# Will this change to a Trainium2 kernel pass its check?

The kernel runs 3 model parts in a row (internlm, longf, tinymoe) on the 8 cores of one Trainium2 chip. It is written with Tile and Bass and kept as a source tree under src/, which a build step joins into one file. The check builds it, runs it in the instruction-level simulator with the race detector on, and compares the outputs with a reference. The source before the change passes.

## The change

~~~diff
--- a/src/common/exchange.py
+++ b/src/common/exchange.py
@@ -9,18 +9,13 @@
         self.used += 1
         got = self.handle.remote_dma_broadcast_einops(out, src, remote_sem=sem, **pattern)
         self.handle.wait_inc(sem, got, acquire=[out])
-    def to_first(self, whole, landing, src):
+    def to_first(self, wholes, pairs):
         sem = self.handle.sems[self.used]
         self.used += 1
-        self.sent.append((sem, first.send(self.tc, self.handle, sem, landing, src), whole))
+        self.sent.append((sem, first.send(self.tc, self.handle, sem, pairs), wholes))
+        return self.sent[-1]
     def collect(self, store):
         first.collect(self.tc, self.handle, self.sent, store)
-    def gather_from(self, senders, out, src, pattern, landing):
-        sems = self.handle.sems[self.used : self.used + 2]
-        self.used += 2
-        got, gained = first.gather_from(self.tc, self.handle, senders, sems, out, src, pattern, landing)
-        self.handle.wait_inc(sems[0], got, acquire=[out[:, :senders]])
-        return sems[1], gained, out[:, senders:]
     def gather(self, out, src, pattern, **sizes):
         self._send(out, src, repeat=pattern, sizes=sizes)
     def scatter(self, out, src, pattern, **sizes):
--- a/src/common/first.py
+++ b/src/common/first.py
@@ -7,30 +7,25 @@
 def route(arm):
     phys = int(logical_to_physical_core_id(arm.logical - arm.logical % CORES, arm.node_id_4))
     return PhysicalAddress.from_phys(phys, node_id=arm.node_id_4), get_dma_mask_from_physical(arm.pa.phys, phys)
-def send(tc, handle, sem, landing, src):
-    gains = {}
+def send(tc, handle, sem, pairs):
+    gains = 0
     for rank, arm in arms(tc, ENGINE.Pool):
         if rank == 0:
-            handle.wait_entry_barrier(synchronizes=[landing(0)])
+            handle.wait_entry_barrier(synchronizes=[landing(0) for landing, _ in pairs])
             continue
         first, mask = route(arm)
-        handle.remote_dma(landing(rank), src, remote_sem=sem, pid=first.pnc, routing_id=first.rid, dma_engine_mask=mask)
-        gains[rank] = mask.bit_count()
-    return sum(gains.values())
-def gather_from(tc, handle, senders, sems, out, src, pattern, landing):
-    gains, got = 0, 0
-    for rank, arm in arms(tc, ENGINE.Pool):
-        if rank < senders:
-            got = handle.remote_dma_broadcast_einops(out, src, remote_sem=sems[0], repeat=pattern)
-        else:
-            first, mask = route(arm)
-            handle.remote_dma(landing(rank), src, remote_sem=sems[1], pid=first.pnc, routing_id=first.rid, dma_engine_mask=mask)
-            gains += mask.bit_count() if arm.logical < CORES else 0
-    return got * senders // CORES, gains
+        for landing, src in pairs:
+            handle.remote_dma(landing(rank), src, remote_sem=sem, pid=first.pnc, routing_id=first.rid, dma_engine_mask=mask)
+        gains += mask.bit_count() * len(pairs) if arm.logical < CORES else 0
+    return gains
+def on_first(tc, store):
+    for rank, _ in arms(tc, ENGINE.SP):
+        if rank == 0:
+            store()
 def collect(tc, handle, received, store):
     for rank, _ in arms(tc, ENGINE.Pool, ENGINE.SP, ENGINE.Activation):
         if rank == 0:
-            for sem, gain, landing in received:
-                handle.wait_inc(sem, gain, acquire=[landing])
+            for sem, gain, landings in received:
+                handle.wait_inc(sem, gain, acquire=landings)
             store()
 
--- a/src/common/program.py
+++ b/src/common/program.py
@@ -16,7 +16,7 @@
         self.turns = Banks(self.arena, [5, 4])
         self.mixes = Banks(self.arena, [5])
         self.heads = Banks(self.arena, [6, 7])
-        self.outputs = Banks(self.arena, [7])
+        self.outputs = Banks(self.arena, [7, 6])
         self.near = Banks(self.arena, [2, 3], width=2)
         self.scores = Banks(self.arena, [4, 5])
         self.sums = Banks(self.arena, [6, 7])
--- a/src/common/softmax.py
+++ b/src/common/softmax.py
@@ -1,13 +1,17 @@
 from src.common.types import ALU, FN, FREE
-def softmax(nc, weights, scores, scale, small):
-    low, bias, total, inverse = (small[:, n, :] for n in range(4))
+def exponents(nc, weights, scores, scale, small):
+    low, bias, total = (small[:, n, :] for n in range(3))
     for n, score in enumerate(scores):
         nc.vector.reduce_max(low[:, n : n + 1], score, axis=FREE, negate=True)
     nc.vector.tensor_single_scalar(bias, low, scale, ALU.mult)
     for n, score in enumerate(scores):
         one = slice(n, n + 1)
         nc.scalar.activation(weights[n], score, FN.Exp, bias=bias[:, one], scale=scale, accum_out=total[:, one])
-    nc.vector.reciprocal(inverse, total)
-    for n in range(len(scores)):
-        nc.vector.tensor_scalar_mul(weights[n], weights[n], inverse[:, n : n + 1])
+def normalize(nc, weights, small):
+    nc.vector.reciprocal(small[:, 3, :], small[:, 2, :])
+    for n, tile in enumerate(weights):
+        nc.vector.tensor_scalar_mul(tile, tile, small[:, 3, n : n + 1])
+def softmax(nc, weights, scores, scale, small):
+    exponents(nc, weights, scores, scale, small)
+    normalize(nc, weights, small)
 
--- a/src/internlm/attention.py
+++ b/src/internlm/attention.py
@@ -1,6 +1,6 @@
 from src.common.evac import copy
 from src.common.pe import chain, flip
-from src.common.softmax import softmax
+from src.common.softmax import exponents, normalize
 from src.common.types import BF16, F32, P
 from src.internlm.config import HEAD, QUERIES, SCALE, TILES
 BANK_TILES = 4
@@ -13,16 +13,22 @@
         k.nc.tensor.matmul(out[:, first:last, :], lhsT=query, rhs=keys[:, first:last, :], start=True, stop=last <= i)
     chain(k.nc, out[:, i, :], [(k.consts.ident[:], k.consts.upto[:])], start=False)
     return out
-def weigh(k, plan, i):
+def begin_weights(k, plan, i):
     scores = [score(k, plan, i, g)[:].rearrange("t j r -> t (j r)") for g in range(QUERIES)]
     tiles = plan.weighted[i] = [plan.weights.take() for _ in range(QUERIES)]
     flat = [t[:].rearrange("t j r -> t (j r)")[:, : (i + 1) * P] for t in tiles]
-    softmax(k.nc, flat, scores, SCALE, plan.small.take()[:])
+    plan.scored[i] = flat, plan.small.take()[:]
+    exponents(k.nc, flat, scores, SCALE, plan.scored[i][1])
+def end_weights(k, plan, i):
+    normalize(k.nc, *plan.scored[i])
+def weigh(k, plan, i):
+    begin_weights(k, plan, i)
+    end_weights(k, plan, i)
 def flip_weights(k, plan, i):
-    count, last = i + 1, i == TILES - 1
-    turned, turns = plan.weightsT.take(), k.pairs if last else k.turns
-    for g, engine in enumerate(("act" if last else "dve", "act")):
-        bank = turns.take("turn", [P, count, P], BF16)
+    count = i + 1
+    turned = plan.weightsT.take()
+    for g, engine in enumerate(("dve", "act")):
+        bank = k.turns.take("turn", [P, count, P], BF16)
         flip(k.nc, bank, [plan.weighted[i][g][:, j, :] for j in range(count)], k.consts.ident)
         copy(k.nc, engine, turned[:, :count, g, :], bank[:])
     plan.weighted[i] = turned
--- a/src/internlm/config.py
+++ b/src/internlm/config.py
@@ -11,6 +11,7 @@
 WEIGHTS = (("w_q", QUERIES * HEAD), ("w_k", HEAD), ("w_v", HEAD))
 CHUNKS = 2
 ANGLE_PARTS = (range(1), range(1, TILES))
-COLUMNS = 256
-READERS = 3
+READ = 768
+NEAR_COLUMNS = READ // 8
+FAR_COLUMNS = (WIDTH - READ) // 8
 
--- a/src/internlm/loads.py
+++ b/src/internlm/loads.py
@@ -1,6 +1,7 @@
 from src.common.stream import Load
 from src.common.types import P
 from src.internlm.config import ANGLE_PARTS, CHUNKS, QUERIES, STEPS, TILES, WEIGHTS
+from src.internlm.tokens import far_columns, near_columns
 def projection_loads(k, plan, c):
     size = STEPS // CHUNKS
     for (name, _), tile in zip(WEIGHTS, plan.w[c]):
@@ -21,7 +22,8 @@
     yield x[2]
     yield from angle_loads(k, plan, 1)
     yield from x[3:]
-def output_loads(k, plan):
-    src = k.ins["internlm_w_o"][:, :].rearrange("(r g p) n -> p r g n", g=QUERIES, p=P)
-    yield Load(plan.w_o, plan.w_o[:], src, "gpsimd")
+def output_loads(k, plan, core):
+    for tile, columns in ((plan.w_near, near_columns(core)), (plan.w_far, far_columns(core))):
+        src = k.ins["internlm_w_o"][:, columns].rearrange("(r g p) n -> p r g n", g=QUERIES, p=P)
+        yield Load(tile, tile[:], src, "gpsimd")
 
--- a/src/internlm/output.py
+++ b/src/internlm/output.py
@@ -1,19 +1,34 @@
-from src.common.first import collect
+from src.common.evac import copy
+from src.common.first import collect, on_first
 from src.common.pe import chain
-from src.common.types import ALU, CORES, F32, P
-from src.internlm.config import COLUMNS, QUERIES, READERS
-def project_out(k, link, plan, i):
-    out = k.outputs.take("proj", [P, COLUMNS], F32)
-    heads = [(r, g) for r in range(CORES) for g in range(QUERIES)]
-    chain(k.nc, out[:], [(plan.mix_all[i][:, r, g, :], plan.w_o[:, r, g, :]) for r, g in heads])
-    y = plan.y.take()
-    k.nc.vector.tensor_tensor(y[:], out[:], plan.x_own[:, i, :], ALU.add)
-    landing = lambda rank: plan.y_all[i][:, rank, :]
-    plan.landed[i] = link.gather_from(READERS, plan.y_all[i][:], y[:], "R t c -> S t R c", landing)
-def store_output(k, link, plan, tiles):
+from src.common.types import CORES, F32, P
+from src.internlm.config import QUERIES, READ
+def project_columns(k, plan, i, w, x):
+    out = k.outputs.take("proj", [P, x.shape[-1]], F32)
+    heads = [(plan.mix_all[i][:, r, g, :], w[:, r, g, :]) for r in range(CORES) for g in range(QUERIES)]
+    chain(k.nc, out[:], [(k.consts.ident[:], x), *heads])
+    return out
+def project_near(k, link, plan, i):
+    out, y = project_columns(k, plan, i, plan.w_near, plan.x_near[:, i, :]), plan.y.take()
+    copy(k.nc, "dve", y[:], out[:])
+    link.gather(plan.y_near[i][:], y[:], "R t c -> S t R c")
+def project_far(k, plan, i):
+    out = project_columns(k, plan, i, plan.w_far, plan.x_far[:, i, :])
+    copy(k.nc, "act", plan.y_far[i][:, 0, :], out[:])
+def send_far(link, plan, tiles):
+    def pair(i):
+        return lambda rank: plan.y_far[i][:, rank, :], plan.y_far[i][:, 0, :]
+    plan.landed[tiles] = link.to_first([plan.y_far[i][:, 1:, :] for i in tiles], [pair(i) for i in tiles])
+def store_near(k, plan, tiles):
     def store():
         for i in tiles:
-            rows = k.outs[0][i * P : (i + 1) * P, :]
-            k.nc.sync.dma_start(out=rows, in_=plan.y_all[i][:].rearrange("t r c -> t (r c)"))
-    collect(k.tc, link.handle, [plan.landed[i] for i in tiles], store)
+            rows = k.outs[0][i * P : (i + 1) * P, 0:READ]
+            k.nc.sync.dma_start(out=rows, in_=plan.y_near[i][:].rearrange("t r c -> t (r c)"))
+    on_first(k.tc, store)
+def store_far(k, link, plan, tiles):
+    def store():
+        for i in tiles:
+            rows = k.outs[0][i * P : (i + 1) * P, READ:]
+            k.nc.sync.dma_start(out=rows, in_=plan.y_far[i][:].rearrange("t r c -> t (r c)"))
+    collect(k.tc, link.handle, [plan.landed[tiles]], store)
 
--- a/src/internlm/plan.py
+++ b/src/internlm/plan.py
@@ -1,7 +1,7 @@
 from src.common.arena import A, B, C, D, Ring
 from src.common.memory import GATHERED, WORK, WORK_END, X_OWN, Y_ALL
 from src.common.types import BF16, CORES, F32, P
-from src.internlm.config import ANGLE_PARTS, CHUNKS, COLUMNS, HEAD, QUERIES, STEPS, TILES, TURNED, WEIGHTS, WIDTH
+from src.internlm.config import ANGLE_PARTS, CHUNKS, FAR_COLUMNS, HEAD, NEAR_COLUMNS, QUERIES, STEPS, TILES, TURNED, WEIGHTS, WIDTH
 ORDER = (1, 2, 3, 4, 0)
 class Plan:
     def __init__(self, k):
@@ -16,10 +16,16 @@
                 at += size * width * 2
         self.xT = Ring(a, "xT", [P, STEPS, P], BF16, D, 2, "attn1")
         self.mix_all = [a.sbuf("mix_all", [P, CORES, QUERIES, P], BF16, GATHERED + 4096 * i, "load-proj1") for i in tiles]
-        self.w_o = a.sbuf("w_o", [P, CORES, QUERIES, COLUMNS], BF16, D + 28_672, "load-proj1")
-        self.y = Ring(a, "y", [P, COLUMNS], BF16, B + 24_576, 3, "proj1-attn2")
-        self.x_own = a.sbuf("x_own", [P, TILES, COLUMNS], BF16, X_OWN, "load-proj1")
-        self.y_all = [a.sbuf("y_all", [P, CORES, COLUMNS], BF16, Y_ALL + 4096 * ORDER.index(i), "load-attn2") for i in tiles]
+        s = k.area(D + 28_672, D + 36_864)
+        self.w_near = s.take("w_near", [P, CORES, QUERIES, NEAR_COLUMNS], BF16, "load-proj1")
+        self.w_far = s.take("w_far", [P, CORES, QUERIES, FAR_COLUMNS], BF16, "load-proj1")
+        self.y = Ring(a, "y", [P, NEAR_COLUMNS], BF16, B + 24_576, 3, "proj1-attn2")
+        s = k.area(X_OWN, Y_ALL)
+        self.x_near = s.take("x_near", [P, TILES, NEAR_COLUMNS], BF16, "load-proj1")
+        self.x_far = s.take("x_far", [P, TILES, FAR_COLUMNS], BF16, "load-proj1")
+        at = [Y_ALL + 4096 * ORDER.index(i) for i in tiles]
+        self.y_near = [a.sbuf("y_near", [P, CORES, NEAR_COLUMNS], BF16, at[i], "load-attn2") for i in tiles]
+        self.y_far = [a.sbuf("y_far", [P, CORES, FAR_COLUMNS], BF16, at[i] + 1536, "load-attn2") for i in tiles]
         self.junk = Ring(a, "junk", [P, WIDTH], BF16, A + 24_576, 1, "load")
         self.gain_wide = a.sbuf("gain_wide", [P, STEPS], F32, A + 28_672, "load")
         s = k.area(WORK, WORK_END)
@@ -38,7 +44,7 @@
         self.weightsT = s.ring("weightsT", [P, TILES, QUERIES, P], BF16, 1, "attn1")
         self.small = s.ring("small", [P, 4, QUERIES], F32, 4, "attn1")
         self.mix = s.ring("mix", [P, QUERIES, P], BF16, 3, "attn1")
-        self.flipped, self.projected, self.heads, self.weighted, self.landed = {}, {}, {}, {}, {}
+        self.flipped, self.projected, self.heads, self.scored, self.weighted, self.landed = {}, {}, {}, {}, {}, {}
     def angles_of(self, i):
         part = next(n for n, tiles in enumerate(ANGLE_PARTS) if i in tiles)
         return [t[:, i - ANGLE_PARTS[part][0], :] for t in self.angles[part]]
--- a/src/internlm/tokens.py
+++ b/src/internlm/tokens.py
@@ -3,8 +3,12 @@
 from src.common.norms import inverse_root, mean_square
 from src.common.pe import flip
 from src.common.types import BF16, P
-from src.internlm.config import CHUNKS, COLUMNS, EPS, STEPS, WIDTH
+from src.internlm.config import CHUNKS, EPS, FAR_COLUMNS, NEAR_COLUMNS, READ, STEPS, WIDTH
 HALF = STEPS // 2
+def near_columns(core):
+    return bass.ds(core * NEAR_COLUMNS, NEAR_COLUMNS)
+def far_columns(core):
+    return bass.ds(core * FAR_COLUMNS + READ, FAR_COLUMNS)
 def fold_gain(k, plan, c):
     size = STEPS // CHUNKS
     if c == 0:
@@ -17,7 +21,8 @@
     one = slice(i, i + 1)
     mean_square(k.nc, plan.mean_square[:, one], plan.x[i][:], WIDTH, plan.junk.take()[:])
     inverse_root(k.nc, plan.root[:, one], plan.mean_square[:, one], EPS, k.consts.half[:])
-    k.nc.gpsimd.tensor_copy(plan.x_own[:, i, :], plan.x[i][:, bass.ds(core * COLUMNS, COLUMNS)])
+    k.nc.gpsimd.tensor_copy(plan.x_near[:, i, :], plan.x[i][:, near_columns(core)])
+    k.nc.gpsimd.tensor_copy(plan.x_far[:, i, :], plan.x[i][:, far_columns(core)])
 def flip_tokens(k, plan, i):
     xT = plan.flipped[i] = plan.xT.take()
     blocks = plan.x[i][:].rearrange("t (p s) -> t s p", s=STEPS)
--- a/src/longf/config.py
+++ b/src/longf/config.py
@@ -14,7 +14,6 @@
 EPS = 1e-5
 WINDOW = 128
 FIRST_TILE = 1
-SOURCE_CORES = 3
 NEAR = 96
 NEAR_TILES = 3
 NEAR_PARTS = (512, 256)
--- a/src/longf/own.py
+++ b/src/longf/own.py
@@ -43,7 +43,7 @@
         h, b = divmod(s, BLOCKS)
         k.nc.tensor.transpose(bank[h * OWN : (h + 1) * OWN, b, :], plan.total[:, s, :], k.consts.ident[:])
     norm(k, plan, plan.y, bank[:].rearrange("p b c -> p (b c)"), plan.mid, "m")
-    link.to_first(plan.midT_all[:], lambda rank: plan.midT_all[:, rank], plan.y[:].rearrange("p (s t) -> p s t", s=STEPS))
+    link.to_first([plan.midT_all[:]], [(lambda rank: plan.midT_all[:, rank], plan.y[:].rearrange("p (s t) -> p s t", s=STEPS))])
 def store_output(k, plan):
     rows = k.outs[1][:, :].rearrange("(r t) (h c) -> h t r c", t=OWN, h=2)
     for h in range(2):
--- a/src/longf/tokens.py
+++ b/src/longf/tokens.py
@@ -1,9 +1,9 @@
 from src.common.evac import copy
 from src.common.pe import cut, flip
 from src.common.types import BF16, P
-from src.longf.config import FIRST_TILE, SOURCE_CORES, STEPS, TILES
+from src.longf.config import FIRST_TILE, STEPS, TILES
 def rows_of(before, j):
-    return before.y_all[FIRST_TILE + j][:, 0:SOURCE_CORES, :].rearrange("t r c -> t (r c)")
+    return before.y_near[FIRST_TILE + j][:].rearrange("t r c -> t (r c)")
 def flip_tokens(k, plan, before, j):
     plan.flipped[j] = plan.xT_last if j == TILES - 1 else plan.xT.take()
     bank = k.flips.take("flip", [P, STEPS, P], BF16)
--- a/src/main.py
+++ b/src/main.py
@@ -2,7 +2,7 @@
 from src.schedule import run
 EIGHT = ("core_a", "core_b", "hbm")
 def input_shard_spec():
-    columns = ("internlm_w_q", "internlm_w_k", "internlm_w_v", "internlm_w_o", "longf_w_up", "tinymoe_gates")
+    columns = ("internlm_w_q", "internlm_w_k", "internlm_w_v", "longf_w_up", "tinymoe_gates")
     experts = ("tinymoe_w_gate", "tinymoe_w_up", "tinymoe_w_down")
     spec = {name: (None, EIGHT) for name in columns} | {name: (EIGHT, None, None) for name in experts}
     return spec | {"longf_b_up": (EIGHT,), "longf_w_down": (EIGHT, None)}
--- a/src/schedule.py
+++ b/src/schedule.py
@@ -26,7 +26,7 @@
 from src.tinymoe.pipeline import Pipeline
 from src.tinymoe.plan import Plan as Plan3
 QUARTER = STEPS1 // 4
-LATER_SENDS = 14
+LATER_SENDS = 13
 class Schedule:
     def __init__(self, k):
         self.k, self.core, self.pool_core = k, k.nc.sync.partition_id(), k.nc.gpsimd.partition_id()
@@ -45,11 +45,11 @@
         self.k.stream.load(loads, self.mark)
     def begin(self):
         self.load(loads1.first_loads(self.k, self.one))
-        self.connect([t[:] for t in self.one.mix_all[:-1] + self.one.y_all[1:-1]], 3 * TILES1 - 5, spare=LATER_SENDS)
+        self.connect([t[:] for t in self.one.mix_all[:-1] + self.one.y_near[1:-1]], 2 * TILES1 - 3, spare=LATER_SENDS)
     def internlm(self):
         k, p = self.k, self.one
         return {
-            "load_w_o": lambda: self.load(loads1.output_loads(k, p)),
+            "load_w_o": lambda: self.load(loads1.output_loads(k, p, self.pool_core)),
             "stats": lambda i: tokens1.statistics(k, p, i, self.pool_core),
             "flip": lambda i: tokens1.flip_tokens(k, p, i),
             "fold": lambda c: tokens1.fold_gain(k, p, c),
@@ -57,16 +57,22 @@
             "turn": lambda i: qkv1.turn_heads(k, p, i),
             "flip_heads": lambda i: qkv1.flip_heads(k, p, i),
             "weigh": lambda i: attention1.weigh(k, p, i),
+            "begin_weights": lambda i: attention1.begin_weights(k, p, i),
+            "end_weights": lambda i: attention1.end_weights(k, p, i),
             "flip_weights": lambda i: attention1.flip_weights(k, p, i),
             "mix": lambda i: attention1.mix_values(k, self.link, p, i),
-            "output": lambda i: output1.project_out(k, self.link, p, i),
-            "store": lambda *tiles: output1.store_output(k, self.link, p, tiles),
+            "near_out": lambda i: output1.project_near(k, self.link, p, i),
+            "far_out": lambda i: output1.project_far(k, p, i),
+            "send_far": lambda *tiles: output1.send_far(self.link, p, tiles),
+            "store_near": lambda *tiles: output1.store_near(k, p, tiles),
+            "store_far": lambda *tiles: output1.store_far(k, self.link, p, tiles),
         }
     def longf(self):
         k, p = self.k, self.two
         def near_links():
-            last = (self.one.mix_all[-1], self.one.y_all[-1], self.one.y_all[0])
-            self.connect([t[:] for t in (p.near_mix_all, p.near_parts, p.near_sum, *last)], 8, "near")
+            one = self.one
+            arrivals = (p.near_mix_all, p.near_parts, p.near_sum, one.mix_all[-1], one.y_near[-1], one.y_near[0], *one.y_far)
+            self.connect([t[:] for t in arrivals], 7, "near")
         def last_links():
             arrivals = (p.mix_all, p.midT_all, p.parts, self.three.parts, self.three.y_all)
             self.connect([t[:] for t in arrivals], 6, "last")
--- a/src/score.py
+++ b/src/score.py
@@ -15,8 +15,13 @@
 weigh = step("weigh")
 flip_weights = step("flip_weights")
 mix = step("mix")
-output = step("output")
-store = step("store")
+begin_weights = step("begin_weights")
+end_weights = step("end_weights")
+near_out = step("near_out")
+far_out = step("far_out")
+send_far = step("send_far")
+store_near = step("store_near")
+store_far = step("store_far")
 late_consts = step("late_consts")
 near_consts = step("near_consts")
 flip2 = step("flip2")
@@ -49,33 +54,33 @@
 load_lift = step("load_lift")
 load_lower = step("load_lower")
 INTERNLM = (
-    stats(0), flip(0), stats(1), fold(0), fold(1), load_w_o(), load_biases(), load_rows(), load_lift(0),
+    stats(0), flip(0), stats(1), fold(0), fold(1), load_w_o(), load_biases(), load_rows(), load_lift(0, 0),
     project(0, 0), project(0, 1), flip(1), project(0, 2), project(0, 3), turn(0), stats(2), load_heads(),
     project(1, 0), project(1, 1), flip(2), project(1, 2), flip_heads(0), weigh(0), project(1, 3), turn(1), stats(3),
     project(2, 0), project(2, 1), flip_heads(1), flip_weights(0), flip(3), weigh(1), mix(0), project(2, 2), project(2, 3),
-    turn(2), late_consts(),
+    turn(2), stats(4), late_consts(),
     project(3, 0), flip_heads(2), flip_weights(1), project(3, 1), mix(1), weigh(2), flip(4), project(3, 2), project(3, 3),
     turn(3), flip_weights(2), project(4, 0), flip_heads(3), mix(2), weigh(3), project(4, 1), project(4, 2), project(4, 3),
-    flip_weights(3), mix(3), stats(4), output(1), output(2), turn(4), output(3),
+    flip_weights(3), turn(4), mix(3), flip_heads(4), begin_weights(4), near_out(1), near_out(2), end_weights(4), near_out(3),
 )
 CROSSING = (
-    links(0), flip2(0), flip2(1), flip_heads(4), weigh(4), project2(0), project2(1), flip_heads2(0), flip_heads2(1),
-    near_consts(),
+    links(0), near_consts(), flip2(0), project2(0), flip2(1), flip_heads2(0), project2(1), flip_weights(4), flip2(2), mark(1),
+    load_lift(0, 1, after=1), store_near(1, 2, 3), flip_heads2(1), project2(2), mix(4), flip_heads2(2),
 )
 LONGF = (
-    flip2(2), mark(1), load_lift(1, 0, after=1), store(1, 2, 3), project2(2), flip_heads2(2),
-    near_attend(0), flip_weights(4), near_attend(1), mix(4), near(0), near_attend(2), near_attend(3),
-    output(4), spread_norm(0), spread_norm(1), weigh2(0), output(0),
-    near(1), mark(2), load_lift(1, 1, after=2), load_lower(0, after=2), near(2), project2(3), near(3), near(4), near(5), near(6),
-    flip_heads2(3), weigh2(1), load_step_biases(), load_small(), flip_weights2(0), mix2(0),
-    near(7), links(1), spread_norm(2), spread_norm(3), weigh2(2), flip_weights2(1), mix2(1), load_own(),
-    near(8), load_lift(2, after=3), load_lower(1, after=3), store(4, 0), warm(2),
+    near_attend(0), near_attend(1), near(0), far_out(1), near_attend(2), near_attend(3),
+    near_out(4), spread_norm(0), spread_norm(1), weigh2(0), weigh2(1),
+    near(1), mark(2), load_lift(1, after=2), near(2), project2(3), far_out(2), far_out(3), near(3), near(4), near(5), near(6),
+    flip_heads2(3), weigh2(2), flip_weights2(0), mix2(0), flip_weights2(1), mix2(1), spread_norm(2), spread_norm(3),
+    far_out(4), far_out(0), near_out(0), load_step_biases(), load_small(),
+    near(7), send_far(0, 1, 2, 3, 4), links(1), weigh2(3), flip_weights2(2), mix2(2), load_own(),
+    near(8), load_lift(2, after=3), load_lower(0, after=3), load_lower(1, after=3), store_near(4, 0),
+    store_far(0, 1, 2, 3, 4), flip_weights2(3), mix2(3), own(0),
 )
 TINYMOE = (
-    tokens3(0), tokens3(1), lift(0, 0), flip_weights2(2), weigh2(3), lift(0, 1), mix2(2), tokens3(2), lift(0, 2),
-    flip_weights2(3), lift(0, 3), mix2(3), own(0), gate(0), load_lift(3), lift(1, 0, 1, 2, 3), gate(1), load_lift(4),
-    load_lower(2), lower(0), load_lower(3), own(1), expert(2), load_lower(4), own(2), expert(3), expert(4),
+    tokens3(0), tokens3(1), lift(0, 0), lift(0, 1), tokens3(2), lift(0, 2), lift(0, 3), gate(0), load_lift(3), own(1),
+    lift(1), gate(1), own(2), lower(0), load_lower(2), load_lift(4), expert(2), load_lower(3), load_lower(4),
     own_lift(0), own_lift(1), own_lift(2), own_lower(0), own_lower(1), own_lower(2), own_lower(3), own_lower(4),
-    own_lower(5), own(3), lower(4), finish(0), own(4), finish(1), finish(2),
+    own_lower(5), own(3), expert(3), expert(4), own(4), lower(4), finish(0), finish(1), finish(2),
 )
 
--- a/src/tinymoe/output.py
+++ b/src/tinymoe/output.py
@@ -14,7 +14,7 @@
 def finish(k, link, plan):
     with k.nc.allow_low_precision(reason="sum of eight in f32, rounded once to the output type"):
         k.nc.vector.tensor_reduce(plan.total[:], plan.parts[:].rearrange("t r c -> t c r"), FREE, ALU.add)
-    link.to_first(plan.y_all[:], lambda rank: plan.y_all[:, rank, :], plan.total[:])
+    link.to_first([plan.y_all[:]], [(lambda rank: plan.y_all[:, rank, :], plan.total[:])])
 def store(k, plan):
     columns = k.outs[2][:, :].rearrange("t (r c) -> t r c", r=CORES)
     k.nc.sync.dma_start(out=columns[:, 0, :], in_=plan.total[:])
--- a/src/tinymoe/plan.py
+++ b/src/tinymoe/plan.py
@@ -18,20 +18,19 @@
             self.gate.append(a.sbuf("gate", [P, STEPS, HIDDEN], BF16, lift, lift_life))
             self.up.append(a.sbuf("up", [P, STEPS, HIDDEN], BF16, lift + MATRIX, lift_life))
             self.down.append(a.sbuf("down", [P, HIDDEN_STEPS, WIDTH], BF16, lower, lower_life))
-        s = k.area(Y_ALL, Y_ALL + 12_288)
+        s = k.area(WORK + 2048, WORK_END - 1760)
+        self.junk = a.sbuf("junk3", [TOKENS, SOURCE_WIDTH], BF16, s.at, "ffn2")
+        self.gated = s.ring("gated", [P, HIDDEN_STEPS, TOKENS], F32, 2, "moe-moe2")
+        self.lifted = s.ring("lifted", [P, HIDDEN_STEPS, TOKENS], F32, 2, "moe-moe2")
         self.hT = s.take("hT", [P, STEPS, TOKENS], BF16, "moe-moe2")
         self.root = s.take("root3", [P, TOKENS], F32, "moe-moe2")
         self.factor = s.take("factor", [P, EXPERTS, TOKENS], F32, "moe-moe2")
-        self.gated = s.ring("gated", [P, HIDDEN_STEPS, TOKENS], F32, 2, "moe-moe2")
-        self.lifted = s.ring("lifted", [P, HIDDEN_STEPS, TOKENS], F32, 2, "moe-moe2")
-        self.hidden = s.ring("hidden3", [P, HIDDEN_STEPS, TOKENS], BF16, 2, "moe-moe2")
-        s = k.area(WORK + 13_824, WORK_END - 1760)
         self.mean_square = s.take("mean_square3", [TOKENS, 1], F32, "moe")
         self.scale = s.take("scale3", [TOKENS, 1], F32, "moe")
         self.high = s.take("high", [TOKENS, 1], BF16, "moe")
         self.low = s.take("low", [TOKENS, 1], F32, "moe")
         self.scales = s.take("scales", [TOKENS, 2, TOKENS], BF16, "moe")
-        self.junk = a.sbuf("junk3", [TOKENS, SOURCE_WIDTH], BF16, D, "moe")
+        self.hidden = k.area(D, D + 1536).ring("hidden3", [P, HIDDEN_STEPS, TOKENS], BF16, 2, "moe-moe2")
         s = k.area(Y_ALL - 256, Y_ALL)
         self.gain = s.take("gain3", [P, STEPS // 2, 2], BF16, "attn2-moe2")
         self.gates = s.take("gates", [TOKENS, EXPERTS], BF16, "attn2-moe2")
~~~

## Review

The diff moves tiles in src/internlm/plan.py and src/tinymoe/plan.py that are placed from the names X_OWN, Y_ALL, WORK and WORK_END; mix_all, placed from GATHERED, stays. Where are these names set, and which tiles of the three plans are placed from them?

~~~text
$ grep -rnE 'X_OWN|Y_ALL|GATHERED|WORK|D \+|, D,|B \+ 24_576|area\(' src
src/tinymoe/plan.py:2:from src.common.memory import GATHERED, WORK, WORK_END, Y_ALL
src/tinymoe/plan.py:21:        s = k.area(Y_ALL, Y_ALL + 12_288)
src/tinymoe/plan.py:28:        s = k.area(WORK + 13_824, WORK_END - 1760)
src/tinymoe/plan.py:34:        self.junk = a.sbuf("junk3", [TOKENS, SOURCE_WIDTH], BF16, D, "moe")
src/tinymoe/plan.py:35:        s = k.area(Y_ALL - 256, Y_ALL)
src/tinymoe/plan.py:38:        s = k.area(GATHERED, GATHERED + 10_240)
src/internlm/plan.py:1:from src.common.arena import A, B, C, D, Ring
src/internlm/plan.py:2:from src.common.memory import GATHERED, WORK, WORK_END, X_OWN, Y_ALL
src/internlm/plan.py:17:        self.xT = Ring(a, "xT", [P, STEPS, P], BF16, D, 2, "attn1")
src/internlm/plan.py:18:        self.mix_all = [a.sbuf("mix_all", [P, CORES, QUERIES, P], BF16, GATHERED + 4096 * i, "load-proj1") for i in tiles]
src/internlm/plan.py:19:        self.w_o = a.sbuf("w_o", [P, CORES, QUERIES, COLUMNS], BF16, D + 28_672, "load-proj1")
src/internlm/plan.py:20:        self.y = Ring(a, "y", [P, COLUMNS], BF16, B + 24_576, 3, "proj1-attn2")
src/internlm/plan.py:21:        self.x_own = a.sbuf("x_own", [P, TILES, COLUMNS], BF16, X_OWN, "load-proj1")
src/internlm/plan.py:22:        self.y_all = [a.sbuf("y_all", [P, CORES, COLUMNS], BF16, Y_ALL + 4096 * ORDER.index(i), "load-attn2") for i in tiles]
src/internlm/plan.py:25:        s = k.area(WORK, WORK_END)
src/common/memory.py:1:from src.common.arena import C, D, END
src/common/memory.py:4:X_OWN = WEIGHTS2 + 23_040
src/common/memory.py:5:Y_ALL = X_OWN + 2560
src/common/memory.py:6:BIASES = Y_ALL + 5 * 4096
src/common/memory.py:7:WORK = BIASES + 1792
src/common/memory.py:8:WORK_END = END
src/common/memory.py:11:GATHERED = D + 8192
src/common/program.py:26:    def area(self, start=CONSTANTS_END, end=END):
src/longf/config.py:6:WORKERS = 6
src/longf/near.py:6:from src.longf.config import EPS, HIDDEN_STEPS, NEAR, NEAR_PARTS, NORMS, ROW_DOWN, ROW_NORMS, ROW_O, ROWS, STEPS, WIDTH, WINDOW, WORKERS
src/longf/near.py:35:    wide_chain(k, plan.near_out, [(plan.near_mix_all[:, r, :], plan.w_o[:, r, :]) for r in range(WORKERS)], False, True)
src/longf/plan.py:2:from src.common.memory import BIASES, EARLY, GATHERED, LATE, WEIGHTS2, WORK, WORK_END, X_OWN, Y_ALL
src/longf/plan.py:8:        s = k.area(WEIGHTS2, X_OWN)
src/longf/plan.py:13:        s = k.area(BIASES, WORK)
src/longf/plan.py:20:        s = k.area(EARLY, LATE)
src/longf/plan.py:26:        s = k.area(WORK, WORK_END - 1760)
src/longf/plan.py:32:        s = k.area(LATE, LATE + 24_576)
src/longf/plan.py:46:        s = k.area(D + 1536, GATHERED)
src/longf/plan.py:48:        self.xT_last = k.arena.sbuf("x2T_last", [P, STEPS, P], BF16, GATHERED + 10_240, "ffn2")
src/longf/plan.py:49:        s = k.area(WORK_END - 1760, WORK_END)
src/longf/plan.py:53:        s = k.area(Y_ALL + 12_288, BIASES)
src/longf/plan.py:57:        s = k.area(X_OWN, Y_ALL)
src/longf/plan.py:60:        s = k.area(WEIGHTS2, WEIGHTS2 + 4608)
src/longf/plan.py:64:        s = k.area(GATHERED + 12_288, GATHERED + 20_480)
src/longf/plan.py:69:        s = k.area(D + 28_672, D + 36_864)
(46 lines in all)
~~~

The grep showed that src/common/memory.py lines 4 to 11 set the names and that src/longf/plan.py also places tiles from X_OWN, Y_ALL, GATHERED, WORK and D. Which tiles lie in those areas there, and in which phases do they live?

~~~text
$ cat -n src/longf/plan.py | sed -n '1,80p'
1	from src.common.arena import D
2	from src.common.memory import BIASES, EARLY, GATHERED, LATE, WEIGHTS2, WORK, WORK_END, X_OWN, Y_ALL
3	from src.common.types import BF16, CORES, F32, P
4	from src.longf.config import HALF, HEADS, HIDDEN_STEPS, NEAR, NEAR_TILES, NORMS, OWN, QKV, ROWS, STEPS, TILES, TOKENS, WIDTH
5	class Plan:
6	    def __init__(self, k):
7	        a = k.arena
8	        s = k.area(WEIGHTS2, X_OWN)
9	        self.w_qkv = s.take("w2_qkv", [P, STEPS, QKV], BF16, "load-attn2")
10	        self.w_o = s.take("w2_o", [P, STEPS, WIDTH], BF16, "load-ffn2")
11	        self.w_up = s.take("w2_up", [P, STEPS, HIDDEN_STEPS * P], BF16, "load-ffn2")
12	        self.w_down = s.take("w2_down", [P, HIDDEN_STEPS, WIDTH], BF16, "load-ffn2")
13	        s = k.area(BIASES, WORK)
14	        self.rows = s.take("rows", [ROWS, WIDTH], BF16, "load-ffn2")
15	        self.b_up = s.take("b_up", [HIDDEN_STEPS, P], BF16, "load-ffn2")
16	        self._attention(k)
17	        self._near(k)
18	        self._own(k)
19	    def _attention(self, k):
20	        s = k.area(EARLY, LATE)
21	        self.weights = s.ring("weights2", [P, 3, P], BF16, 4, "attn2-crit2")
22	        self.weightsT = s.ring("weights2T", [P, 3, P], BF16, 4, "attn2-crit2")
23	        self.small = s.ring("small2", [P, 4, HEADS], F32, 4, "attn2-crit2")
24	        self.qkv = s.take("qkv2", [P, TILES, QKV], BF16, "attn2-crit2")
25	        self.qkT = s.take("qk2T", [P, 2, TOKENS], BF16, "attn2-crit2")
26	        s = k.area(WORK, WORK_END - 1760)
27	        self.mix = s.take("mix2", [P, TOKENS], BF16, "attn2-ffn2")
28	        self.mix_all = s.take("mix2_all", [P, CORES, OWN], BF16, "attn2-ffn2")
29	        self.near_wide = s.take("near_wide", [NEAR, WIDTH], BF16, "crit2")
30	        self.scored, self.weighted, self.flipped = {}, {}, {}
31	    def _near(self, k):
32	        s = k.area(LATE, LATE + 24_576)
33	        self.xT = s.ring("x2T", [P, STEPS, P], BF16, 2, "attn2")
34	        self.near_mix = s.take("near_mix", [P, NEAR], BF16, "attn2-crit2")
35	        self.near_mix_all = s.take("near_mix_all", [P, CORES, NEAR], BF16, "attn2-crit2")
36	        self.near_mask = s.take("near_mask", [NEAR, NEAR_TILES * P], BF16, "attn2-crit2")
37	        self.picks = [s.take("pick", [P, NEAR], BF16, "attn2-crit2") for _ in range(2)]
38	        self.near_hidden = s.take("near_hidden", [P, HIDDEN_STEPS, NEAR], BF16, "crit2")
39	        self.near_mid = s.take("near_mid", [NEAR, WIDTH], BF16, "crit2")
40	        self.near_midT = s.take("near_midT", [P, STEPS, NEAR], BF16, "crit2")
41	        self.near_part = s.take("near_part", [NEAR, WIDTH], BF16, "crit2")
42	        columns = WIDTH // CORES
43	        self.near_parts = s.take("near_parts", [NEAR, CORES, columns], BF16, "attn2-crit2")
44	        self.near_sum = s.take("near_sum", [NEAR, CORES, columns], F32, "attn2-crit2")
45	        self.near_total = s.take("near_total", [NEAR, columns], F32, "crit2")
46	        s = k.area(D + 1536, GATHERED)
47	        self.norms = s.take("norms", [P, len(NORMS), WIDTH], BF16, "attn2-ffn2")
48	        self.xT_last = k.arena.sbuf("x2T_last", [P, STEPS, P], BF16, GATHERED + 10_240, "ffn2")
49	        s = k.area(WORK_END - 1760, WORK_END)
50	        self.near_y = s.take("near_y", [NEAR, WIDTH], BF16, "crit2-out")
51	        self.scratch = s.ring("scratch2", [P, 24], F32, 2, "crit2-ffn2")
52	    def _own(self, k):
53	        s = k.area(Y_ALL + 12_288, BIASES)
54	        self.part = s.take("part2", [P, CORES, STEPS, OWN], BF16, "ffn2")
55	        self.mid = s.take("mid2", [P, HALF], BF16, "ffn2")
56	        self.midT = s.take("mid2T", [P, STEPS, OWN], BF16, "ffn2")
57	        s = k.area(X_OWN, Y_ALL)
58	        self.sum = s.take("sum2", [P, HALF], F32, "ffn2")
59	        self.total = s.take("total2", [P, STEPS, OWN], BF16, "ffn2")
60	        s = k.area(WEIGHTS2, WEIGHTS2 + 4608)
61	        self.hidden = s.take("hidden2", [P, HIDDEN_STEPS, TOKENS], BF16, "ffn2-out")
62	        self.wide = s.take("wide2", [P, HALF], BF16, "ffn2-out")
63	        self.y = s.take("y2", [P, HALF], BF16, "ffn2-out")
64	        s = k.area(GATHERED + 12_288, GATHERED + 20_480)
65	        self.midT_all = s.take("mid2T_all", [P, CORES, STEPS, OWN], BF16, "attn2-ffn2")
66	        self.x_own = s.take("x2_own", [P, HALF], BF16, "attn2-ffn2")
67	        self.biases = s.take("biases", [P, HIDDEN_STEPS + STEPS], BF16, "attn2-ffn2")
68	        self.eighth = s.take("b_down_eighth", [P, STEPS], F32, "attn2-ffn2")
69	        s = k.area(D + 28_672, D + 36_864)
70	        self.parts = s.take("parts2", [P, CORES, STEPS * OWN], BF16, "attn2-ffn2")
~~~

The plan's line 48 places xT_last at GATHERED + 10_240, inside mix_all[2] (GATHERED + 8192, 4096 bytes), which far_out(2) now reads late; lines 57, 64 and 69 overlap x_near, mix_all[3] and w_near likewise. Who takes these tiles in the score: what do flip2, project2, near and own map to?

~~~text
$ cat -n src/schedule.py | sed -n '28,107p'
28	QUARTER = STEPS1 // 4
29	LATER_SENDS = 14
30	class Schedule:
31	    def __init__(self, k):
32	        self.k, self.core, self.pool_core = k, k.nc.sync.partition_id(), k.nc.gpsimd.partition_id()
33	        self.one, self.two, self.three = Plan1(k), Plan2(k), Plan3(k)
34	        self.links = ExitStack()
35	        self.link = self.mark = None
36	        self.steps = self.internlm() | self.longf() | self.tinymoe()
37	    def connect(self, outs, sends, stream=None, spare=0):
38	        self.links.close()
39	        self.link = self.links.enter_context(exchange(self.k.tc, outs, sends, stream, spare))
40	    def play(self, steps):
41	        for step in steps:
42	            self.mark = step.after
43	            self.steps[step.name](*step.numbers)
44	    def load(self, loads):
45	        self.k.stream.load(loads, self.mark)
46	    def begin(self):
47	        self.load(loads1.first_loads(self.k, self.one))
48	        self.connect([t[:] for t in self.one.mix_all[:-1] + self.one.y_all[1:-1]], 3 * TILES1 - 5, spare=LATER_SENDS)
49	    def internlm(self):
50	        k, p = self.k, self.one
51	        return {
52	            "load_w_o": lambda: self.load(loads1.output_loads(k, p)),
53	            "stats": lambda i: tokens1.statistics(k, p, i, self.pool_core),
54	            "flip": lambda i: tokens1.flip_tokens(k, p, i),
55	            "fold": lambda c: tokens1.fold_gain(k, p, c),
56	            "project": lambda i, q: qkv1.project(k, p, i, range(q * QUARTER, (q + 1) * QUARTER)),
57	            "turn": lambda i: qkv1.turn_heads(k, p, i),
58	            "flip_heads": lambda i: qkv1.flip_heads(k, p, i),
59	            "weigh": lambda i: attention1.weigh(k, p, i),
60	            "flip_weights": lambda i: attention1.flip_weights(k, p, i),
61	            "mix": lambda i: attention1.mix_values(k, self.link, p, i),
62	            "output": lambda i: output1.project_out(k, self.link, p, i),
63	            "store": lambda *tiles: output1.store_output(k, self.link, p, tiles),
64	        }
65	    def longf(self):
66	        k, p = self.k, self.two
67	        def near_links():
68	            last = (self.one.mix_all[-1], self.one.y_all[-1], self.one.y_all[0])
69	            self.connect([t[:] for t in (p.near_mix_all, p.near_parts, p.near_sum, *last)], 8, "near")
70	        def last_links():
71	            arrivals = (p.mix_all, p.midT_all, p.parts, self.three.parts, self.three.y_all)
72	            self.connect([t[:] for t in arrivals], 6, "last")
73	        group = attention2.near_group()
74	        tile = attention2.tile_group
75	        near_steps = (
76	            lambda: near.begin_projection(k, p, self.one),
77	            lambda: near.end_projection(k, p),
78	            lambda: near.norm_mid(k, p, tokens2.flip_tokens(k, p, self.one, TILES2 - 1)),
79	            lambda: near.flip_mid(k, p),
80	            lambda: near.lift(k, p),
81	            lambda: near.begin_lower(k, p),
82	            lambda: near.lower(k, self.link, p),
83	            lambda: near.sum_parts(k, self.link, p),
84	            lambda: near.finish(k, p),
85	        )
86	        near_attention = (
87	            lambda: attention2.score_heads(k, p, group),
88	            lambda: attention2.soften(k, p, group),
89	            lambda: attention2.flip_weights(k, p, group),
90	            lambda: (attention2.mix_values(k, p, group, p.near_mix[:]), attention2.gather_near(self.link, p)),
91	        )
92	        own_steps = (
93	            lambda: attention2.scatter_own(self.link, p),
94	            lambda: own.project(k, p),
95	            lambda: own.gather_mid(k, self.link, p),
96	            lambda: own.scatter_parts(self.link, p),
97	            lambda: own.finish(k, self.link, p),
98	        )
99	        return {
100	            "mark": lambda n: k.marks.pass_by(k.nc.tensor, n),
101	            "late_consts": lambda: k.consts.late(),
102	            "warm": lambda n: keep_warm(k.nc, k.flips.take("warm", [P, 512], F32)[:], p.w_o[:, 0, 0:512], 2 * n),
103	            "near_consts": lambda: near.constants(k, p),
104	            "spread_norm": lambda n: near.spread_norm(k, p, n),
105	            "flip2": lambda j: tokens2.flip_tokens(k, p, self.one, j)(),
106	            "project2": lambda j: qkv2.project(k, p, j),
107	            "flip_heads2": lambda j: qkv2.flip_heads(k, p, j),
~~~

The plan's line 48 places xT_last inside the bytes of mix_all[2]. Where do flip_tokens, xT_last, x_own, load_own and the tiles of lines 57 to 69 get written or read, and by which engine?

~~~text
$ grep -rnE 'flip_tokens|xT_last|flipped\[|midT_all|x_own|plan\.parts|before\b|plan\.norms|plan\.biases|plan\.eighth|plan\.sum\b' src/longf
src/longf/tokens.py:5:def rows_of(before, j):
src/longf/tokens.py:6:    return before.y_all[FIRST_TILE + j][:, 0:SOURCE_CORES, :].rearrange("t r c -> t (r c)")
src/longf/tokens.py:7:def flip_tokens(k, plan, before, j):
src/longf/tokens.py:8:    plan.flipped[j] = plan.xT_last if j == TILES - 1 else plan.xT.take()
src/longf/tokens.py:10:    flip(k.nc, bank, cut(rows_of(before, j)), k.consts.ident)
src/longf/tokens.py:11:    return lambda: copy(k.nc, "dve", plan.flipped[j][:], bank[:])
src/longf/near.py:22:def begin_projection(k, plan, before):
src/longf/near.py:25:    wide_chain(k, out, [bias, *((pick[:], rows_of(before, n)) for n, pick in enumerate(plan.picks))], True, False)
src/longf/near.py:30:        copy(k.nc, engine, plan.norms[:, n, columns], out[:])
src/longf/near.py:32:    gain, bias = (plan.norms[:NEAR, NORMS.index(f"{x}_{which}"), :] for x in "gb")
src/longf/plan.py:48:        self.xT_last = k.arena.sbuf("x2T_last", [P, STEPS, P], BF16, GATHERED + 10_240, "ffn2")
src/longf/plan.py:65:        self.midT_all = s.take("mid2T_all", [P, CORES, STEPS, OWN], BF16, "attn2-ffn2")
src/longf/plan.py:66:        self.x_own = s.take("x2_own", [P, HALF], BF16, "attn2-ffn2")
src/longf/own.py:8:    k.nc.vector.tensor_tensor(plan.sum[:], sums, residual[:], ALU.add)
src/longf/own.py:9:    gain, bias = (plan.norms[:, NORMS.index(f"{x}_{which}"), :] for x in "gb")
src/longf/own.py:10:    layer_norm_pairs(k.nc, out[:], plan.sum[:], gain, bias, EPS, plan.scratch.take(), plan.wide[:], k.consts.half[:])
src/longf/own.py:18:    norm(k, plan, plan.mid, out[:], plan.x_own, "a")
src/longf/own.py:19:    k.nc.vector.tensor_single_scalar(plan.eighth[:], plan.biases[:, HIDDEN_STEPS:], 1.0 / CORES, ALU.mult)
src/longf/own.py:24:    link.gather(plan.midT_all[:], plan.midT[:], "R p s t -> S p R s t")
src/longf/own.py:27:    chain(k.nc, bank[:], [(plan.w_up[:, s, f * P : (f + 1) * P], plan.midT_all[:, :, s, :]) for s in range(STEPS)])
src/longf/own.py:28:    k.nc.scalar.activation(plan.hidden[:, f, :], bank[:], FN.Gelu_apprx_tanh, bias=plan.biases[:, f : f + 1])
src/longf/own.py:32:    sums, bias = bank[:].rearrange("p (r t) -> p r t", t=OWN), plan.eighth[:, s : s + 1]
src/longf/own.py:38:    link.scatter(plan.parts[:], plan.part[:].rearrange("p r s t -> p r (s t)"), "R p S c -> S p R c")
src/longf/own.py:40:    add_parts(k.nc, plan.total[:].rearrange("p s t -> p (s t)"), plan.parts[:])
src/longf/own.py:46:    link.to_first(plan.midT_all[:], lambda rank: plan.midT_all[:, rank], plan.y[:].rearrange("p (s t) -> p s t", s=STEPS))
src/longf/own.py:52:        k.nc.scalar.dma_start(out=rows[h][:, 1:, :], in_=plan.midT_all[half, 1:].rearrange("p r s t -> p r (s t)"))
src/longf/loads.py:30:        yield Load(plan.biases, plan.biases[:, columns], k.ins[f"longf_{name}"][:].rearrange("(s p) -> p s", p=P), "gpsimd")
src/longf/loads.py:31:def load_own_rows(k, plan, before):
src/longf/loads.py:34:        rows = rows_of(before, tile)[first : first + OWN, :]
src/longf/loads.py:36:            k.nc.sync.dma_start(out=plan.x_own[h * OWN : (h + 1) * OWN, :], in_=rows[:, h * HALF : (h + 1) * HALF])
src/longf/qkv.py:9:    chain(k.nc, out[:], [bias, *((plan.flipped[j][:, s, :], plan.w_qkv[:, s, :]) for s in range(STEPS))])
~~~

Line 78 of src/schedule.py passes flip_tokens for the last tile to norm_mid, and src/longf/tokens.py lines 8 and 11 show that its callback copies into xT_last. How do the arena's lives and phases work, and what does an overlap of lives cause: where are they defined and enforced?

~~~text
$ grep -rnE 'class |def |life|PHASE|phase|"crit2"|alloc|overlap|assert|raise' src/common/arena.py
8:PHASES = ("load", "attn1", "proj1", "attn2", "crit2", "ffn2", "moe", "moe2", "out")
9:def size_of(shape, dtype):
11:class Arena:
12:    def __init__(self, tc, stack):
17:    def fresh(self, name):
20:    def claim(self, name, at, size, life):
21:        first, last = (PHASES.index(x) for x in (life.split("-") * 2)[:2])
22:        assert at % 32 == 0 and at + size <= END, (name, at, size)
25:            assert not clash, f"{name} and {other} share bytes"
27:    def put(self, name, shape, dtype, at):
30:    def sbuf(self, name, shape, dtype, at, life):
31:        self.claim(name, at, size_of(shape, dtype), life)
33:    def psum(self, name, shape, dtype, bank):
34:        assert bank + -(-prod(shape[1:]) * BYTES[dtype] // BANK) <= 8, name
37:class Area:
38:    def __init__(self, arena, start, end):
40:    def _room(self, name, shape, dtype, count=1):
43:        assert self.at <= self.end, f"{name} ends at {self.at}, past {self.end}"
45:    def take(self, name, shape, dtype, life):
46:        return self.arena.sbuf(name, shape, dtype, self._room(name, shape, dtype), life)
47:    def ring(self, name, shape, dtype, count, life):
48:        return Ring(self.arena, name, shape, dtype, self._room(name, shape, dtype, count), count, life)
49:class Banks:
50:    def __init__(self, arena, banks, width=1):
52:    def take(self, name, shape, dtype):
56:class Ring:
57:    def __init__(self, arena, name, shape, dtype, at, count, life):
60:        arena.claim(name, at, self.size * count, life)
61:    def take(self):
~~~

The schedule's line 78 hands flip_tokens for the last tile to norm_mid, and src/longf/tokens.py line 11 returns a vector copy into it. Does norm_mid really run that copy in near(2)?

~~~text
$ cat -n src/longf/near.py | sed -n '18,60p'
18	    keep(nc, plan.near_mask[:], -1, ALU.is_ge, WINDOW + 1, 2, MASKED)
19	def wide_chain(k, out, pairs, start, stop, banks=COLUMNS):
20	    for columns in banks:
21	        chain(k.nc, out[:, columns], [(lhsT, rhs[:, columns]) for lhsT, rhs in pairs], start=start, stop=stop)
22	def begin_projection(k, plan, before):
23	    out = plan.near_out = k.near.take("near_out", BANKS, F32)
24	    bias = (k.consts.row(ROW_O, ROWS, NEAR), plan.rows[:])
25	    wide_chain(k, out, [bias, *((pick[:], rows_of(before, n)) for n, pick in enumerate(plan.picks))], True, False)
26	def spread_norm(k, plan, n):
27	    for columns, engine in zip(COLUMNS, ("act", "dve")):
28	        out = k.sums.take("spread", [P, columns.stop - columns.start], F32)
29	        chain(k.nc, out[:], [(k.consts.row(ROW_NORMS + n, ROWS, P), plan.rows[:, columns])])
30	        copy(k.nc, engine, plan.norms[:, n, columns], out[:])
31	def norm(k, plan, out, z, which, begun):
32	    gain, bias = (plan.norms[:NEAR, NORMS.index(f"{x}_{which}"), :] for x in "gb")
33	    layer_norm(k.nc, out, z, gain, bias, EPS, plan.scratch.take(), plan.near_wide[:], k.consts.half[:], begun)
34	def end_projection(k, plan):
35	    wide_chain(k, plan.near_out, [(plan.near_mix_all[:, r, :], plan.w_o[:, r, :]) for r in range(WORKERS)], False, True)
36	def norm_mid(k, plan, begun):
37	    norm(k, plan, plan.near_mid[:], plan.near_out[:, 0:WIDTH], "a", begun)
38	def flip_mid(k, plan):
39	    bank = k.flips.take("flip", [P, STEPS, NEAR], BF16)
40	    flip(k.nc, bank, cut(plan.near_mid[:]), k.consts.ident)
41	    copy(k.nc, "dve", plan.near_midT[:], bank[:])
42	def lift(k, plan):
43	    bank = k.sums.take("near_hidden", [P, HIDDEN_STEPS, NEAR], F32)
44	    ones = k.consts.ident[0:HIDDEN_STEPS, 0:HIDDEN_STEPS].unsqueeze(2).to_broadcast([HIDDEN_STEPS, HIDDEN_STEPS, NEAR])
45	    k.nc.tensor.matmul(bank[:], lhsT=plan.b_up[:], rhs=ones, start=True, stop=False)
46	    for f in range(HIDDEN_STEPS):
47	        pairs = [(plan.w_up[:, s, f * P : (f + 1) * P], plan.near_midT[:, s, :]) for s in range(STEPS)]
48	        chain(k.nc, bank[:, f, :], pairs, start=False, stop=f == HIDDEN_STEPS - 1)
49	    k.nc.scalar.activation(plan.near_hidden[:], bank[:], FN.Gelu_apprx_tanh)
50	def begin_lower(k, plan):
51	    out = plan.near_down = k.near.take("near_down", BANKS, F32)
52	    bias = (k.consts.row(ROW_DOWN, ROWS, NEAR, k.consts.eighth), plan.rows[:])
53	    wide_chain(k, out, [bias, (k.consts.eighth[:NEAR, :NEAR], plan.near_mid[:])], True, False)
54	def lower(k, link, plan):
55	    pairs = [(plan.near_hidden[:, f, :], plan.w_down[:, f, :]) for f in range(HIDDEN_STEPS)]
56	    for columns, engine in zip(COLUMNS, ("act", "dve")):
57	        wide_chain(k, plan.near_down, pairs, False, True, [columns])
58	        copy(k.nc, engine, plan.near_part[:, columns], plan.near_down[:, columns])
59	    link.scatter(plan.near_parts[:], plan.near_part[:], "R t (S c) -> S t R c")
60	def sum_parts(k, link, plan):
~~~

near(2) passes the copy into xT_last as begun through src/longf/near.py lines 36 to 37 and 33; layer_norm was not shown. The arena has a clash assert at line 25 on declared phases. What do claim, put and Ring do when an old tile is read after a new tile is written there?

~~~text
$ cat -n src/common/arena.py | sed -n '1,70p'
1	from math import prod
2	from src.common.types import BYTES
3	SLOT = 36_864
4	A, B, C, D = (n * SLOT for n in range(4))
5	SMALL = 4 * SLOT
6	END = 212_800
7	BANK = 2048
8	PHASES = ("load", "attn1", "proj1", "attn2", "crit2", "ffn2", "moe", "moe2", "out")
9	def size_of(shape, dtype):
10	    return -(-prod(shape[1:]) * BYTES[dtype] // 32) * 32
11	class Arena:
12	    def __init__(self, tc, stack):
13	        self.pool = stack.enter_context(tc.sbuf_pool(name="arena", bufs=1))
14	        self.banks = stack.enter_context(tc.psum_pool(name="banks", bufs=1))
15	        self.spots = []
16	        self.count = 0
17	    def fresh(self, name):
18	        self.count += 1
19	        return f"{name}_{self.count}"
20	    def claim(self, name, at, size, life):
21	        first, last = (PHASES.index(x) for x in (life.split("-") * 2)[:2])
22	        assert at % 32 == 0 and at + size <= END, (name, at, size)
23	        for other, lo, hi, since, until in self.spots:
24	            clash = at < hi and lo < at + size and first <= until and since <= last
25	            assert not clash, f"{name} and {other} share bytes"
26	        self.spots.append((name, at, at + size, first, last))
27	    def put(self, name, shape, dtype, at):
28	        label = self.fresh(name)
29	        return self.pool.tile(list(shape), dtype, name=label, tag=label, offset=at)
30	    def sbuf(self, name, shape, dtype, at, life):
31	        self.claim(name, at, size_of(shape, dtype), life)
32	        return self.put(name, shape, dtype, at)
33	    def psum(self, name, shape, dtype, bank):
34	        assert bank + -(-prod(shape[1:]) * BYTES[dtype] // BANK) <= 8, name
35	        label = self.fresh(name)
36	        return self.banks.tile(list(shape), dtype, name=label, tag=label, offset=bank * BANK)
37	class Area:
38	    def __init__(self, arena, start, end):
39	        self.arena, self.at, self.end = arena, start, end
40	    def _room(self, name, shape, dtype, count=1):
41	        at = self.at
42	        self.at += size_of(shape, dtype) * count
43	        assert self.at <= self.end, f"{name} ends at {self.at}, past {self.end}"
44	        return at
45	    def take(self, name, shape, dtype, life):
46	        return self.arena.sbuf(name, shape, dtype, self._room(name, shape, dtype), life)
47	    def ring(self, name, shape, dtype, count, life):
48	        return Ring(self.arena, name, shape, dtype, self._room(name, shape, dtype, count), count, life)
49	class Banks:
50	    def __init__(self, arena, banks, width=1):
51	        self.arena, self.places, self.turn = arena, banks[::width], 0
52	    def take(self, name, shape, dtype):
53	        bank = self.places[self.turn % len(self.places)]
54	        self.turn += 1
55	        return self.arena.psum(name, shape, dtype, bank)
56	class Ring:
57	    def __init__(self, arena, name, shape, dtype, at, count, life):
58	        self.arena, self.name, self.shape, self.dtype, self.at, self.count, self.turn = arena, name, list(shape), dtype, at, count, 0
59	        self.size = size_of(shape, dtype)
60	        arena.claim(name, at, self.size * count, life)
61	    def take(self):
62	        at = self.at + self.size * (self.turn % self.count)
63	        self.turn += 1
64	        return self.arena.put(self.name, self.shape, self.dtype, at)
~~~

The schedule's line 78 evaluates flip_tokens before norm_mid, whose copy is named begun in src/longf/near.py line 33. Where is begun called, and which other steps use the PSUM banks 6 and 7 that the diff gives to outputs?

~~~text
$ grep -rnE 'begun|Banks\(|k\.(outputs|heads|sums|pairs|turns|wide|mixes|scores|flips)\.take|LATE|EARLY' src
src/tinymoe/tokens.py:7:    bank = k.flips.take("flip", [P, SOURCE_STEPS, TOKENS], BF16)
src/tinymoe/tokens.py:22:    root = k.sums.take("root", [P, TOKENS], F32)
src/tinymoe/tokens.py:25:    factor = k.sums.take("factor", [P, EXPERTS, TOKENS], F32)
src/schedule.py:29:LATER_SENDS = 14
src/schedule.py:48:        self.connect([t[:] for t in self.one.mix_all[:-1] + self.one.y_all[1:-1]], 3 * TILES1 - 5, spare=LATER_SENDS)
src/schedule.py:102:            "warm": lambda n: keep_warm(k.nc, k.flips.take("warm", [P, 512], F32)[:], p.w_o[:, 0, 0:512], 2 * n),
src/internlm/tokens.py:25:        bank = k.flips.take("flip", [P, HALF, P], BF16)
src/internlm/output.py:6:    out = k.outputs.take("proj", [P, COLUMNS], F32)
src/internlm/qkv.py:7:        plan.projected[i] = k.heads.take("qkv", [P, QKV], F32)
src/internlm/qkv.py:34:    bank = k.flips.take("flip", [P, TURNED, P], BF16)
src/common/memory.py:9:EARLY = C
src/common/memory.py:10:LATE = C + 12_288
src/common/program.py:13:        self.flips = Banks(self.arena, [0, 1])
src/common/program.py:14:        self.pairs = Banks(self.arena, [2, 3])
src/common/program.py:15:        self.wide = Banks(self.arena, [2, 3, 4, 5], width=2)
src/common/program.py:16:        self.turns = Banks(self.arena, [5, 4])
src/common/program.py:17:        self.mixes = Banks(self.arena, [5])
src/common/program.py:18:        self.heads = Banks(self.arena, [6, 7])
src/common/program.py:19:        self.outputs = Banks(self.arena, [7])
src/common/program.py:20:        self.near = Banks(self.arena, [2, 3], width=2)
src/common/program.py:21:        self.scores = Banks(self.arena, [4, 5])
src/common/program.py:22:        self.sums = Banks(self.arena, [6, 7])
src/common/program.py:23:        self.lifts = Banks(self.arena, [2, 3, 2, 3, 4, 5, 2, 3, 4, 5])
src/common/program.py:24:        self.lone = Banks(self.arena, [0])
src/common/program.py:25:        self.own = Banks(self.arena, [4, 5, 0])
src/common/norms.py:13:def layer_norm(nc, out, z, gain, bias, eps, scratch, wide, half, begun=None):
src/common/norms.py:17:    if begun:
src/common/norms.py:18:        begun()
src/longf/tokens.py:9:    bank = k.flips.take("flip", [P, STEPS, P], BF16)
src/longf/near.py:28:        out = k.sums.take("spread", [P, columns.stop - columns.start], F32)
src/longf/near.py:31:def norm(k, plan, out, z, which, begun):
src/longf/near.py:33:    layer_norm(k.nc, out, z, gain, bias, EPS, plan.scratch.take(), plan.near_wide[:], k.consts.half[:], begun)
src/longf/near.py:36:def norm_mid(k, plan, begun):
src/longf/near.py:37:    norm(k, plan, plan.near_mid[:], plan.near_out[:, 0:WIDTH], "a", begun)
src/longf/near.py:39:    bank = k.flips.take("flip", [P, STEPS, NEAR], BF16)
src/longf/near.py:43:    bank = k.sums.take("near_hidden", [P, HIDDEN_STEPS, NEAR], F32)
src/longf/plan.py:2:from src.common.memory import BIASES, EARLY, GATHERED, LATE, WEIGHTS2, WORK, WORK_END, X_OWN, Y_ALL
src/longf/plan.py:20:        s = k.area(EARLY, LATE)
src/longf/plan.py:32:        s = k.area(LATE, LATE + 24_576)
src/longf/attention.py:23:    out = k.scores.take("score2", [group.count, width], F32)
(48 lines in all)
~~~

src/common/norms.py lines 17 to 18 run begun inside near(2), before project2(3) and far_out(2); outputs and sums alternate over banks 6 and 7. Two tiles put at one offset meet in Tile: does docs say whether Tile orders by bytes, waits for a release, or ignores the overlap?

~~~text
$ grep -rnE 'overlap|offset=|same bytes|last use|releas|deadlock|cycle' docs
(library or docs, not printed)
~~~

Of the lines printed, docs/SKILL.md line 167 points to pool.tile with offset= for a Tile kernel that is short of SBUF or PSUM even though it has tiles whose lives do not meet. Which lines of the Tile library say how a tile at an offset is released, waited for, or refused?

~~~text
$ grep -rnE '(offset=N|explicit offset|offset-placed|overlapping tile|overlapping (byte|offset|address|range)|released tile|after (it|the tile) (was|is|has been) released|read.after.release|same offset|share.* bytes|[Dd]eadlock)' lib/concourse
(library or docs, not printed)
~~~

That grep pointed to tile_rust.pyi line 1070 on pairs of tensors that share bytes under different names, and to tile_scheduler.py lines 119 to 146, the function that reports a deadlock of Tile's scheduler; unless its hook raises, it raises a DeadlockException, with any slot waits in the text. Which documentation page describes tiles placed with an offset, and does the second tile's first write wait for all users of the first?

~~~text
$ grep -rnE 'offset=N|`offset=|tile\(.*offset|at an offset|explicit offset|first write waits|slot wait|slot_wait|share bytes|shares bytes' docs
(library or docs, not printed)
~~~

The grep pointed to docs/trainium-docs/programming-models/02-tile.md lines 48 to 65: tiles with offsets may overlap, and Tile still adds waits on the first write. How far do those waits reach: to users of the old tile emitted before, or also to a use emitted after the new tile's write, as far_out(2) would be?

~~~text
$ cat -n docs/trainium-docs/programming-models/02-tile.md | sed -n '44,68p'
(library or docs, not printed)
~~~

The Tile page answered for SBUF and PSUM tiles placed with offset=: Tile holds back a tile's first write until the last use of every tile that was written before it on the same bytes. Bytes: mix_all[2] is GATHERED + 8192 to 12_288, xT_last starts at 10_240. Open: scheduler reordering, project2's bank, semaphore counts, entry barriers, and tinymoe tiles at GATHERED. Does the check stop on xT_last's wait?

## Verdict

1. The change splits the output projection. The diff's LONGF row emits near(2), project2(3), far_out(2), so mix_all[2] is still read after near(2). Before, output(2) stood in INTERNLM, long before near(2).
2. src/internlm/plan.py line 18 puts mix_all[2] at GATHERED + 8192, 4096 bytes long. src/longf/plan.py line 48 puts xT_last at GATHERED + 10_240, inside it. arena.py lines 24 and 25 refuse shared bytes only where the declared phases overlap too; load-proj1 and ffn2 do not, so this overlap raises no assertion.
3. src/schedule.py line 78, near.py lines 33 and 37, and norms.py lines 17 to 18 make near(2) run the vector copy of longf/tokens.py line 11 into xT_last.
4. The Tile page, line 48, makes that first write wait for the last use of mix_all[2], likely including far_out(2). project2(3) reads xT_last (longf/qkv.py line 9) and stands ahead of far_out(2) in the score. The copy waits for far_out(2), which waits behind project2(3), which waits for the copy: a cycle.
5. Open: the scheduler might move far_out(2) ahead, which was not read. Semaphore counts, entry barriers and tinymoe tiles at GATHERED (tinymoe/plan.py line 38) were not closed. The first risk weighs most and likely ends as a deadlock.

Forecast: deadlock.

## The check

~~~text
tile_stack_internlm_longf_tinymoe.py: 38 modules, 1379 lines
E   concourse.bass_interp.DeadlockException: Deadlock detected!
E   Tile gates_111_225 (needed by I-4115, InstRemoteWaitInc from src/common/stream.py:19) is waiting for a slot of tag 'gates_111' (without tag= or offset=, a tile's tag is its name) of pool 'arena' (bufs=1); live tiles on the bytes of that tag's free slots: x_far_26_140.
E   Tile x2T_last_71_185 (needed by I-1423, InstTensorCopy from src/common/evac.py:6) is waiting for a slot of tag 'x2T_last_71' (without tag= or offset=, a tile's tag is its name) of pool 'arena' (bufs=1); live tiles on the bytes of that tag's free slots: mix_all_20_134.
E   If tiles on the same bytes must be live at the same time, give one of them other bytes, for example with offset= or a larger ring window.
Core 0 deadlocked waiting for tile slot gates_111_225 (space=SB, bytes=4096, tag=Some("gates_111_arena_97")) in I-4115
Core 0 deadlocked waiting for tile slot x2T_last_71_185 (space=SB, bytes=196608, tag=Some("x2T_last_71_arena_97")) in I-1423
(cores stuck: [0]; every core's waits and its program are in check.log)
1 failed
~~~

## Finding the cause

The check named x2T_last waiting on mix_all_20, as expected, and also gates_111 waiting on x_far_26. Whether the second wait is a cycle of its own is open. How does the changed src/tinymoe/plan.py lay out gates, hidden3 at D and the other tiles?

~~~text
$ cat -n src/tinymoe/plan.py | sed -n '1,60p'
1	from src.common.arena import A, B, C, D
2	from src.common.memory import GATHERED, WORK, WORK_END, Y_ALL
3	from src.common.types import BF16, CORES, F32, P
4	from src.tinymoe.config import COLUMNS, EXPERTS, HIDDEN, HIDDEN_STEPS, SOURCE_WIDTH, STEPS, TOKENS, WIDTH
5	MATRIX = 12_288
6	PLACES = (
7	    (A, "attn1-moe", A + 2 * MATRIX, "attn1-moe"),
8	    (B, "load-moe", B + 2 * MATRIX, "crit2-moe"),
9	    (C + MATRIX, "ffn2-moe", C, "moe"),
10	    (A, "moe2", A + 2 * MATRIX, "moe2"),
11	    (B, "moe2", B + 2 * MATRIX, "moe2"),
12	)
13	class Plan:
14	    def __init__(self, k):
15	        a = k.arena
16	        self.gate, self.up, self.down = [], [], []
17	        for lift, lift_life, lower, lower_life in PLACES:
18	            self.gate.append(a.sbuf("gate", [P, STEPS, HIDDEN], BF16, lift, lift_life))
19	            self.up.append(a.sbuf("up", [P, STEPS, HIDDEN], BF16, lift + MATRIX, lift_life))
20	            self.down.append(a.sbuf("down", [P, HIDDEN_STEPS, WIDTH], BF16, lower, lower_life))
21	        s = k.area(WORK + 2048, WORK_END - 1760)
22	        self.junk = a.sbuf("junk3", [TOKENS, SOURCE_WIDTH], BF16, s.at, "ffn2")
23	        self.gated = s.ring("gated", [P, HIDDEN_STEPS, TOKENS], F32, 2, "moe-moe2")
24	        self.lifted = s.ring("lifted", [P, HIDDEN_STEPS, TOKENS], F32, 2, "moe-moe2")
25	        self.hT = s.take("hT", [P, STEPS, TOKENS], BF16, "moe-moe2")
26	        self.root = s.take("root3", [P, TOKENS], F32, "moe-moe2")
27	        self.factor = s.take("factor", [P, EXPERTS, TOKENS], F32, "moe-moe2")
28	        self.mean_square = s.take("mean_square3", [TOKENS, 1], F32, "moe")
29	        self.scale = s.take("scale3", [TOKENS, 1], F32, "moe")
30	        self.high = s.take("high", [TOKENS, 1], BF16, "moe")
31	        self.low = s.take("low", [TOKENS, 1], F32, "moe")
32	        self.scales = s.take("scales", [TOKENS, 2, TOKENS], BF16, "moe")
33	        self.hidden = k.area(D, D + 1536).ring("hidden3", [P, HIDDEN_STEPS, TOKENS], BF16, 2, "moe-moe2")
34	        s = k.area(Y_ALL - 256, Y_ALL)
35	        self.gain = s.take("gain3", [P, STEPS // 2, 2], BF16, "attn2-moe2")
36	        self.gates = s.take("gates", [TOKENS, EXPERTS], BF16, "attn2-moe2")
37	        s = k.area(GATHERED, GATHERED + 10_240)
38	        self.parts = s.take("parts3", [TOKENS, CORES, COLUMNS], F32, "ffn2-out")
39	        self.y_all = s.take("y3_all", [TOKENS, CORES, COLUMNS], BF16, "ffn2-out")
40	        self.total = s.take("total3", [TOKENS, COLUMNS], BF16, "ffn2-out")
41	        self.part = a.sbuf("part3", [TOKENS, WIDTH], F32, C, "moe2-out")
~~~

The check's message names gates_111 in a stream load and x2T_last in a vector copy. Where do the steps that load gates and the far_out steps stand in the changed score, relative to near(2) and project2(3)?

~~~text
$ grep -rnE 'load_small|near\(2\)|far_out\(|load_heads|flip2\(|project2\(' src/score.py
43:load_heads = step("load_heads")
47:load_small = step("load_small")
58:    project(0, 0), project(0, 1), flip(1), project(0, 2), project(0, 3), turn(0), stats(2), load_heads(),
67:    links(0), near_consts(), flip2(0), project2(0), flip2(1), flip_heads2(0), project2(1), flip_weights(4), flip2(2), mark(1),
68:    load_lift(0, 1, after=1), store_near(1, 2, 3), flip_heads2(1), project2(2), mix(4), flip_heads2(2),
71:    near_attend(0), near_attend(1), near(0), far_out(1), near_attend(2), near_attend(3),
73:    near(1), mark(2), load_lift(1, after=2), near(2), project2(3), far_out(2), far_out(3), near(3), near(4), near(5), near(6),
75:    far_out(4), far_out(0), near_out(0), load_step_biases(), load_small(),
~~~

Moving xT_last needs bytes free while it is live, and D + 0 to D + 1536 is a candidate. Which src/common lines and load steps use D, SLOT, EARLY, LATE or WEIGHTS2, and who loads gates and gain3?

~~~text
$ grep -rnE 'SLOT|WEIGHTS2|EARLY|LATE|\bD\b|plan\.gates|\.gates\b|load_small|plan\.gain\b' src
src/tinymoe/tokens.py:10:        k.nc.vector.tensor_scalar_mul(plan.hT[:, n, :], bank[:, n % SOURCE_STEPS, :], plan.gain[:, n // 2, n % 2 : n % 2 + 1])
src/tinymoe/tokens.py:27:        chain(nc, factor[:, x, :], [(plan.gates[:, x : x + 1].to_broadcast([TOKENS, P]), scale) for scale in both])
src/tinymoe/plan.py:1:from src.common.arena import A, B, C, D
src/tinymoe/plan.py:33:        self.hidden = k.area(D, D + 1536).ring("hidden3", [P, HIDDEN_STEPS, TOKENS], BF16, 2, "moe-moe2")
src/tinymoe/plan.py:36:        self.gates = s.take("gates", [TOKENS, EXPERTS], BF16, "attn2-moe2")
src/tinymoe/loads.py:5:    yield Load(plan.gates, plan.gates[:], k.ins["tinymoe_gates"][:, :])
src/tinymoe/loads.py:6:    yield Load(plan.gain, plan.gain[:], k.ins["tinymoe_g_m"][:].rearrange("(s p b) -> p s b", p=P, b=2), "gpsimd")
src/score.py:47:load_small = step("load_small")
src/score.py:75:    far_out(4), far_out(0), near_out(0), load_step_biases(), load_small(),
src/schedule.py:29:LATER_SENDS = 13
src/schedule.py:48:        self.connect([t[:] for t in self.one.mix_all[:-1] + self.one.y_near[1:-1]], 2 * TILES1 - 3, spare=LATER_SENDS)
src/schedule.py:156:            "load_small": lambda: self.load(loads3.small_loads(k, p)),
src/internlm/tokens.py:15:        k.nc.vector.tensor_copy(plan.gain_wide[:], plan.gain[:])
src/internlm/plan.py:1:from src.common.arena import A, B, C, D, Ring
src/internlm/plan.py:17:        self.xT = Ring(a, "xT", [P, STEPS, P], BF16, D, 2, "attn1")
src/internlm/plan.py:19:        s = k.area(D + 28_672, D + 36_864)
src/internlm/loads.py:17:    yield Load(plan.gain, plan.gain[:], k.ins["internlm_g_a"][:].rearrange("(p s) -> p s", s=STEPS), "scalar")
src/common/arena.py:3:SLOT = 36_864
src/common/arena.py:4:A, B, C, D = (n * SLOT for n in range(4))
src/common/arena.py:5:SMALL = 4 * SLOT
src/common/memory.py:1:from src.common.arena import C, D, END
src/common/memory.py:3:WEIGHTS2 = CONSTANTS_END
src/common/memory.py:4:X_OWN = WEIGHTS2 + 23_040
src/common/memory.py:9:EARLY = C
src/common/memory.py:10:LATE = C + 12_288
src/common/memory.py:11:GATHERED = D + 8192
src/longf/plan.py:1:from src.common.arena import D
src/longf/plan.py:2:from src.common.memory import BIASES, EARLY, GATHERED, LATE, WEIGHTS2, WORK, WORK_END, X_OWN, Y_ALL
src/longf/plan.py:8:        s = k.area(WEIGHTS2, X_OWN)
src/longf/plan.py:20:        s = k.area(EARLY, LATE)
src/longf/plan.py:32:        s = k.area(LATE, LATE + 24_576)
src/longf/plan.py:46:        s = k.area(D + 1536, GATHERED)
src/longf/plan.py:60:        s = k.area(WEIGHTS2, WEIGHTS2 + 4608)
src/longf/plan.py:69:        s = k.area(D + 28_672, D + 36_864)
~~~

The check's message gives waits for I-1423 and I-4115. What does check.log list for the engines that hold waiting instructions: does the PE wait in project2(3) behind x2T_last?

~~~text
$ grep -rnE 'x2T_last|I-1423|I-4115|mix_all_20|waiting for|x_far_26' check.log
2:Core 0, ins I-1426, InstTensorScalarPtr from src/common/norms.py:20 deadlocked waiting for instruction I-1423, InstTensorCopy from src/common/evac.py:6 to start in instruction I-1426
3:Core 0, ins I-1427, InstActivation from src/common/norms.py:23 deadlocked waiting for instruction I-1426, InstTensorScalarPtr from src/common/norms.py:20 to complete in instruction I-1427
4:Core 0, ins I-1428, InstActivation from src/common/norms.py:23 deadlocked waiting for instruction I-1426, InstTensorScalarPtr from src/common/norms.py:20 to complete in instruction I-1428
5:Core 0, ins I-1428, InstActivation from src/common/norms.py:23 deadlocked waiting for instruction I-1427, InstActivation from src/common/norms.py:23 to start in instruction I-1428
6:Core 0, ins I-1429, InstTensorTensor from src/common/norms.py:25 deadlocked waiting for instruction I-1427, InstActivation from src/common/norms.py:23 to complete in instruction I-1429
7:Core 0, ins I-1429, InstTensorTensor from src/common/norms.py:25 deadlocked waiting for instruction I-1426, InstTensorScalarPtr from src/common/norms.py:20 to start in instruction I-1429
8:Core 0, ins I-1430, InstTensorTensor from src/common/norms.py:26 deadlocked waiting for instruction I-1429, InstTensorTensor from src/common/norms.py:25 to complete in instruction I-1430
9:Core 0, ins I-1431, InstTensorTensor from src/common/norms.py:25 deadlocked waiting for instruction I-1428, InstActivation from src/common/norms.py:23 to complete in instruction I-1431
10:Core 0, ins I-1431, InstTensorTensor from src/common/norms.py:25 deadlocked waiting for instruction I-1430, InstTensorTensor from src/common/norms.py:26 to start in instruction I-1431
11:Core 0, ins I-1432, InstTensorTensor from src/common/norms.py:26 deadlocked waiting for instruction I-1431, InstTensorTensor from src/common/norms.py:25 to complete in instruction I-1432
12:Core 0, ins I-1435, InstMatmult from src/common/pe.py:6 deadlocked waiting for instruction I-1423, InstTensorCopy from src/common/evac.py:6 to complete in instruction I-1435
13:Core 0, ins I-1436, InstMatmult from src/common/pe.py:6 deadlocked waiting for instruction I-1423, InstTensorCopy from src/common/evac.py:6 to complete in instruction I-1436
14:Core 0, ins I-1436, InstMatmult from src/common/pe.py:6 deadlocked waiting for instruction I-1435, InstMatmult from src/common/pe.py:6 to start in instruction I-1436
15:Core 0, ins I-1437, InstMatmult from src/common/pe.py:6 deadlocked waiting for instruction I-1423, InstTensorCopy from src/common/evac.py:6 to complete in instruction I-1437
16:Core 0, ins I-1437, InstMatmult from src/common/pe.py:6 deadlocked waiting for instruction I-1436, InstMatmult from src/common/pe.py:6 to start in instruction I-1437
17:Core 0, ins I-1438, InstMatmult from src/common/pe.py:6 deadlocked waiting for instruction I-1423, InstTensorCopy from src/common/evac.py:6 to complete in instruction I-1438
[cut]
~~~

check.log lines 12 to 17 show matrix multiplies I-1435 to I-1438 waiting for copy I-1423, with I-1436 and I-1437 each also waiting for the one before to start; gates waits for x_far, whose last readers likely queue behind them. Which internlm tiles lie on D to D + 1536, and until which phase?

~~~text
$ cat -n src/internlm/plan.py | sed -n '5,48p'
5	ORDER = (1, 2, 3, 4, 0)
6	class Plan:
7	    def __init__(self, k):
8	        a = k.arena
9	        tiles = range(TILES)
10	        self.x = [a.sbuf("x", [P, WIDTH], BF16, C + 4096 * i, "load-attn1") for i in tiles]
11	        size, at, self.w = STEPS // CHUNKS, C + 20_480, []
12	        for c in range(CHUNKS):
13	            self.w.append([])
14	            for name, width in WEIGHTS:
15	                self.w[c].append(a.sbuf(name, [P, size, width], BF16, at, "load-attn1"))
16	                at += size * width * 2
17	        self.xT = Ring(a, "xT", [P, STEPS, P], BF16, D, 2, "attn1")
18	        self.mix_all = [a.sbuf("mix_all", [P, CORES, QUERIES, P], BF16, GATHERED + 4096 * i, "load-proj1") for i in tiles]
19	        s = k.area(D + 28_672, D + 36_864)
20	        self.w_near = s.take("w_near", [P, CORES, QUERIES, NEAR_COLUMNS], BF16, "load-proj1")
21	        self.w_far = s.take("w_far", [P, CORES, QUERIES, FAR_COLUMNS], BF16, "load-proj1")
22	        self.y = Ring(a, "y", [P, NEAR_COLUMNS], BF16, B + 24_576, 3, "proj1-attn2")
23	        s = k.area(X_OWN, Y_ALL)
24	        self.x_near = s.take("x_near", [P, TILES, NEAR_COLUMNS], BF16, "load-proj1")
25	        self.x_far = s.take("x_far", [P, TILES, FAR_COLUMNS], BF16, "load-proj1")
26	        at = [Y_ALL + 4096 * ORDER.index(i) for i in tiles]
27	        self.y_near = [a.sbuf("y_near", [P, CORES, NEAR_COLUMNS], BF16, at[i], "load-attn2") for i in tiles]
28	        self.y_far = [a.sbuf("y_far", [P, CORES, FAR_COLUMNS], BF16, at[i] + 1536, "load-attn2") for i in tiles]
29	        self.junk = Ring(a, "junk", [P, WIDTH], BF16, A + 24_576, 1, "load")
30	        self.gain_wide = a.sbuf("gain_wide", [P, STEPS], F32, A + 28_672, "load")
31	        s = k.area(WORK, WORK_END)
32	        self.gain = s.take("gain", [P, STEPS], BF16, "load-attn1")
33	        self.angles = [
34	            [s.take(name, [P, len(part), HEAD // 2], BF16, "load-attn1") for name in ("cos", "sin")] for part in ANGLE_PARTS
35	        ]
36	        self.root = s.take("root", [P, TILES], F32, "load-attn1")
37	        self.mean_square = s.take("mean_square", [P, TILES], F32, "load-attn1")
38	        self.raw = s.ring("raw", [P, TURNED, HEAD], BF16, 1, "attn1")
39	        self.qk = s.ring("qk", [P, TURNED, HEAD], BF16, 1, "attn1")
40	        self.part = s.ring("part", [P, 2, TURNED, HEAD], BF16, 1, "attn1")
41	        self.qkT = s.take("qkT", [P, TILES, TURNED, P], BF16, "attn1")
42	        self.v = s.take("v", [P, TILES, HEAD], BF16, "attn1")
43	        self.weights = s.ring("weights", [P, TILES, P], BF16, 2, "attn1")
44	        self.weightsT = s.ring("weightsT", [P, TILES, QUERIES, P], BF16, 1, "attn1")
45	        self.small = s.ring("small", [P, 4, QUERIES], F32, 4, "attn1")
46	        self.mix = s.ring("mix", [P, QUERIES, P], BF16, 3, "attn1")
47	        self.flipped, self.projected, self.heads, self.scored, self.weighted, self.landed = {}, {}, {}, {}, {}, {}
48	    def angles_of(self, i):
~~~

The tinymoe plan places hidden3 at D from phase moe on. Before xT_last may move to D, its readers and the first writers of hidden3 must be known: where is plan.hidden taken in src/tinymoe, and where is plan.flipped read?

~~~text
$ grep -rnE 'hidden\.take|\.flipped\b|xT_last|plan\.junk|k\.outputs|k\.heads|k\.sums' src
src/tinymoe/tokens.py:13:    mean_square(nc, plan.mean_square[:], rows, SOURCE_WIDTH, plan.junk[:])
src/tinymoe/tokens.py:22:    root = k.sums.take("root", [P, TOKENS], F32)
src/tinymoe/tokens.py:25:    factor = k.sums.take("factor", [P, EXPERTS, TOKENS], F32)
src/tinymoe/experts.py:17:    gated, lifted, hidden = plan.gated.take(), plan.lifted.take(), plan.hidden.take()
src/tinymoe/pipeline.py:12:        banks, gated, lifted, hidden = lift_banks(k), plan.gated.take(), plan.lifted.take(), plan.hidden.take()
src/internlm/tokens.py:22:    mean_square(k.nc, plan.mean_square[:, one], plan.x[i][:], WIDTH, plan.junk.take()[:])
src/internlm/tokens.py:27:    xT = plan.flipped[i] = plan.xT.take()
src/internlm/output.py:7:    out = k.outputs.take("proj", [P, x.shape[-1]], F32)
src/internlm/plan.py:47:        self.flipped, self.projected, self.heads, self.scored, self.weighted, self.landed = {}, {}, {}, {}, {}, {}
src/internlm/attention.py:36:    out = (k.sums if i == TILES - 1 else k.mixes).take("mix", [HEAD, QUERIES, P], F32)
src/internlm/qkv.py:7:        plan.projected[i] = k.heads.take("qkv", [P, QKV], F32)
src/internlm/qkv.py:8:    out, xT, size = plan.projected[i], plan.flipped[i], STEPS // CHUNKS
src/longf/tokens.py:8:    plan.flipped[j] = plan.xT_last if j == TILES - 1 else plan.xT.take()
src/longf/tokens.py:11:    return lambda: copy(k.nc, "dve", plan.flipped[j][:], bank[:])
src/longf/near.py:28:        out = k.sums.take("spread", [P, columns.stop - columns.start], F32)
src/longf/near.py:43:    bank = k.sums.take("near_hidden", [P, HIDDEN_STEPS, NEAR], F32)
src/longf/plan.py:30:        self.scored, self.weighted, self.flipped = {}, {}, {}
src/longf/plan.py:48:        self.xT_last = k.arena.sbuf("x2T_last", [P, STEPS, P], BF16, GATHERED + 10_240, "ffn2")
src/longf/attention.py:51:    sums = k.sums.take("mix2", [P, group.count], F32)
src/longf/qkv.py:7:    out = k.sums.take("qkv2", [P, QKV], F32)
src/longf/qkv.py:9:    chain(k.nc, out[:], [bias, *((plan.flipped[j][:, s, :], plan.w_qkv[:, s, :]) for s in range(STEPS))])
~~~

The reads of hidden3 and of flipped tiles depend on the emission order. Which steps of the changed score stand between near(2) and the first lift of TINYMOE, so that hidden3 can only be written after project2(3)?

~~~text
$ cat -n src/score.py | sed -n '64,86p'
64	    flip_weights(3), turn(4), mix(3), flip_heads(4), begin_weights(4), near_out(1), near_out(2), end_weights(4), near_out(3),
65	)
66	CROSSING = (
67	    links(0), near_consts(), flip2(0), project2(0), flip2(1), flip_heads2(0), project2(1), flip_weights(4), flip2(2), mark(1),
68	    load_lift(0, 1, after=1), store_near(1, 2, 3), flip_heads2(1), project2(2), mix(4), flip_heads2(2),
69	)
70	LONGF = (
71	    near_attend(0), near_attend(1), near(0), far_out(1), near_attend(2), near_attend(3),
72	    near_out(4), spread_norm(0), spread_norm(1), weigh2(0), weigh2(1),
73	    near(1), mark(2), load_lift(1, after=2), near(2), project2(3), far_out(2), far_out(3), near(3), near(4), near(5), near(6),
74	    flip_heads2(3), weigh2(2), flip_weights2(0), mix2(0), flip_weights2(1), mix2(1), spread_norm(2), spread_norm(3),
75	    far_out(4), far_out(0), near_out(0), load_step_biases(), load_small(),
76	    near(7), send_far(0, 1, 2, 3, 4), links(1), weigh2(3), flip_weights2(2), mix2(2), load_own(),
77	    near(8), load_lift(2, after=3), load_lower(0, after=3), load_lower(1, after=3), store_near(4, 0),
78	    store_far(0, 1, 2, 3, 4), flip_weights2(3), mix2(3), own(0),
79	)
80	TINYMOE = (
81	    tokens3(0), tokens3(1), lift(0, 0), lift(0, 1), tokens3(2), lift(0, 2), lift(0, 3), gate(0), load_lift(3), own(1),
82	    lift(1), gate(1), own(2), lower(0), load_lower(2), load_lift(4), expert(2), load_lower(3), load_lower(4),
83	    own_lift(0), own_lift(1), own_lift(2), own_lower(0), own_lower(1), own_lower(2), own_lower(3), own_lower(4),
84	    own_lower(5), own(3), expert(3), expert(4), own(4), lower(4), finish(0), finish(1), finish(2),
85	)
~~~

The score's lines 73 and 81 put project2(3) before far_out(2) and the first lift of TINYMOE later still; internlm/plan.py line 17 uses D in phase attn1 for xT. The grep shows flipped read in longf/qkv.py line 9 and hidden taken in tinymoe. Does xT_last at D cure both waits?

The message names x2T_last (I-1423, the vector copy of src/longf/tokens.py line 11) waiting for its slot, on whose bytes mix_all_20 is live. src/longf/plan.py line 48 places x2T_last at GATHERED + 10_240, inside mix_all[2], which spans GATHERED + 8192 to GATHERED + 12_288. The change moved the last read of mix_all[2] to far_out(2), behind near(2) and project2(3) in line 73 of src/score.py. The printed lines of check.log show matrix multiplies I-1435 to I-1438 waiting for I-1423; far_out(2) likely queues behind them. So the copy likely waits for far_out(2), far_out(2) for project2(3), and project2(3) for the copy. gates, in the last 256 bytes below Y_ALL, waits for x_far, likely because the later far_out steps are stuck in the same queue. The declared phases proj1 and ffn2 hid the overlap from the arena.

~~~diff
--- a/src/longf/plan.py
+++ b/src/longf/plan.py
@@ -45,7 +45,7 @@
         self.near_total = s.take("near_total", [NEAR, columns], F32, "crit2")
         s = k.area(D + 1536, GATHERED)
         self.norms = s.take("norms", [P, len(NORMS), WIDTH], BF16, "attn2-ffn2")
-        self.xT_last = k.arena.sbuf("x2T_last", [P, STEPS, P], BF16, GATHERED + 10_240, "ffn2")
+        self.xT_last = k.arena.sbuf("x2T_last", [P, STEPS, P], BF16, D, "ffn2")
         s = k.area(WORK_END - 1760, WORK_END)
         self.near_y = s.take("near_y", [NEAR, WIDTH], BF16, "crit2-out")
         self.scratch = s.ring("scratch2", [P, 24], F32, 2, "crit2-ffn2")
~~~

The kernel likely passes. At D the tile meets the old xT ring, whose phase is attn1, and hidden3, which is emitted only after project2(3). The copy then needs no far_out step, far_out(2) and its successors should run, x_far should be released, and the load of gates should go ahead.

~~~text
tile_stack_internlm_longf_tinymoe.py: 38 modules, 1379 lines
Relative error of output 0 in the simulator: 3.731e-03
Relative error of output 1 in the simulator: 7.226e-03
Relative error of output 2 in the simulator: 8.276e-03
1 passed
~~~

## Why

In src/longf/plan.py, xT_last began at GATHERED + 10_240, inside mix_all[2]. The changed score emitted near(2), which copies into xT_last, then project2(3), which reads it, then far_out(2), which reads mix_all[2]. The build stopped: copy I-1423 waited for the slot of x2T_last, on whose bytes mix_all_20 was live, and matrix multiplies waited for that copy. The printed waits do not name far_out(2); it likely stood behind those multiplies and so closed the cycle. Moving xT_last alone to D made the check pass, so the wait of gates on x_far needed no cure of its own. In these runs xT_last on the bytes of mix_all[2] held with the last read of mix_all[2] emitted before near(2) and failed with it emitted after project2(3); that later read held once xT_last lay at D.

Read before the verdict: src/longf/plan.py:1-80, src/schedule.py:28-107, src/longf/near.py:18-60, src/common/arena.py:1-70, docs/trainium-docs/programming-models/02-tile.md:44-68.
